# Will this change to a Trainium2 kernel pass its check?

The kernel runs 3 model parts in a row (retnet, t5enc, opt) on the 8 cores of one Trainium2 chip. It is written with Tile and Bass and kept as a source tree under src/, which a build step joins into one file. The check builds it, runs it in the instruction-level simulator with the race detector on, and compares the outputs with a reference. The source before the change passes.

## The change

~~~diff
--- a/src/schedule.py
+++ b/src/schedule.py
@@ -10,10 +10,10 @@
     ("retnet", "hold"), ("t5enc", "wk0"), ("retnet", "open_ffn m5 O3 X2 U0 X3 hold"), ("t5enc", "wk1 wq0"),
     ("retnet", "O4 H0 U1 X4 hold"), ("t5enc", "wq1"), ("retnet", "O5 H1 X5 hold close"),
     ("t5enc", "tiles load_gains wv0 wv1"),
-    ("retnet", "open_rows U2 D0 H2 U3 D1 H3 F0 U4 D2 hold"), ("t5enc", "bias0"),
-    ("retnet", "H4 F1 U5"), ("t5enc", "gains x0"), ("retnet", "H5 D3 hold"), ("t5enc", "bias1"),
-    ("retnet", "F2"), ("t5enc", "x1"), ("retnet", "D4 hold F3"), ("t5enc", "bias2 x2"), ("retnet", "D5 hold F4"),
-    ("t5enc", "bias3 kp0,0 qp0,0"), ("retnet", "F5 hold close"), ("t5enc", "r0 ke0,0 qe0,0 x3 k1,0 q1,0 load_up"),
+    ("retnet", "open_rows U2 D0 H2 U3 F0 D1 H3 U4 F1 D2 hold"), ("t5enc", "bias0"),
+    ("retnet", "H4 U5 F2"), ("t5enc", "gains x0"), ("retnet", "H5 D3 hold"), ("t5enc", "bias1 x1"),
+    ("retnet", "F3 D4 hold"), ("t5enc", "bias2 x2"), ("retnet", "F4 D5 hold"), ("t5enc", "bias3 kp0,0 qp0,0 r0"),
+    ("retnet", "F5 hold close"), ("t5enc", "ke0,0 qe0,0 x3 k1,0 q1,0 load_up"),
     ("retnet", "S0 S1 S2 S3"), ("t5enc", "x4 x5 load_out"), ("retnet", "S4 S5"), ("t5enc", "load_gate kp0,1 r1 ke0,1"),
 )
 keep_apart(
@@ -30,7 +30,7 @@
     ("opt", "table open late_consts"),
 )
 keep_apart(
-    t5enc_plan.PLACES, "wg wu x1all1 hidall gs us ge wd Rh x1res parts yp sums yown", opt_plan.PLACES,
+    t5enc_plan.PLACES, "wg wu x1all1 hidall gs gr ge wd Rh x1res parts yp sums yown", opt_plan.PLACES,
     "rows xn_full q0 k0 v0_first v0_last h res1 bias mask stats eps bn mv rstd first_gb first_gb32 vrow vcol own_gb")
 keep_apart(
     t5enc_plan.PLACES, "hidall wd parts yp sums yown late_rows", opt_plan.PLACES,
--- a/src/t5enc/down.py
+++ b/src/t5enc/down.py
@@ -37,7 +37,7 @@
     add_parts(L.nc, L.own_rows[:], L.sums[tt][:], L.parts[tt])
     L.next.give(L.rows_block, tt)
     L.output.store(tt, L.next.landing(tt))
-LATE_RANK = 60.0
+LATE_RANK = 0.0
 SLOTS = {"late": 2, "late_y": 2}
 def plan_late(L, plan):
     ops, last, arrived = [], None, {}
--- a/src/t5enc/ffn.py
+++ b/src/t5enc/ffn.py
@@ -16,11 +16,11 @@
 def hidden(L, half, j):
     nc = L.nc
     R = L.Rh[:, half * HALF : (half + 1) * HALF]
-    gs, ge, us = (L.tile(name, [P, HALF], F32) for name in ("gs", "ge", "us"))
+    gs, ge, gr = (L.tile(name, [P, HALF], F32) for name in ("gs", "ge", "gr"))
     nc.vector.tensor_tensor(out=gs[:], in0=L.gu[half, j, "g"].ps[:], in1=R, op=ALU.mult)
     nc.scalar.activation(ge[:], gs[:], ACT.Gelu_apprx_tanh)
-    nc.vector.tensor_tensor(out=us[:], in0=L.gu[half, j, "u"].ps[:], in1=R, op=ALU.mult)
+    nc.gpsimd.tensor_tensor(out=gr[:], in0=ge[:], in1=R, op=ALU.mult)
     own, sibling = (L.hidall[half][j][:, slot] for slot in range(2))
-    nc.vector.tensor_tensor(out=own, in0=us[:], in1=ge[:], op=ALU.mult)
+    nc.vector.tensor_tensor(out=own, in0=L.gu[half, j, "u"].ps[:], in1=gr[:], op=ALU.mult)
     L.hidden_block.pair(sibling, own, L.hidden_block.take(), L.hidden_block.take())
 
--- a/src/t5enc/plan.py
+++ b/src/t5enc/plan.py
@@ -17,7 +17,7 @@
         ("kT", 2 * PAIRS * T), ("qT", 2 * PAIRS * T), ("v", 2 * TT * OWN), ("Z", 2 * ZW, 4),
         ("SB", 4 * T, 3), ("P", 2 * T, 4), ("PT", 4 * TT * HALF, 2)),
     lay(R4,
-        ("hidall", 4 * HALF, 2 * FT), ("gs", 4 * HALF, 2), ("us", 4 * HALF, 2), ("ge", 4 * HALF, 2)),
+        ("hidall", 4 * HALF, 2 * FT), ("gs", 4 * HALF, 2), ("gr", 4 * HALF, 2), ("ge", 4 * HALF, 2)),
     lay(R4 + 45056, ("Rh", 4 * T)),
     lay(R5, ("wg", 2 * KT * FT * P)),
     lay(PROJ, ("wk", KT * OWN, 2), ("wq", KT * OWN, 2), ("wv", KT * OWN, 2)),
~~~

## Review

The change reorders schedule slots, sets LATE_RANK to 0.0, replaces tile us by gr and moves a multiply to GpSimd in src/t5enc/ffn.py. Which lines of src/ mention LATE_RANK, late_y, or the tiles us, gr, gs and ge?

~~~text
$ grep -rnE 'LATE_RANK|late_y|"us"|"gr"|"gs"|"ge"|\bus\b|\bgr\b|SLOTS' src
src/main.py:18:        opt = Opt(program, lambda plan: down.plan_late(t5enc, plan), down.SLOTS)
src/retnet/start_pe.py:54:    def _turn_x(self, gr, b):
src/retnet/start_pe.py:55:        L, cs = self.L, (2 * gr, 2 * gr + 1)
src/retnet/start_pe.py:57:            if part == gr and b0 <= b < b1:
src/retnet/start_pe.py:59:        out = L.xT[b][:, 2 * gr : 2 * gr + 2].rearrange("p c j t -> p (c j) t")
src/retnet/start_pe.py:60:        gains = L.gaT[:, 2 * gr : 2 * gr + 2, :].rearrange("p c j -> p (c j)")
src/retnet/start_pe.py:62:        self._turn((b, gr), pieces, self._scaled(out, GRANULE, gains), room=b + 1 if gr == 0 else None)
src/schedule.py:33:    t5enc_plan.PLACES, "wg wu x1all1 hidall gs us ge wd Rh x1res parts yp sums yown", opt_plan.PLACES,
src/common/planner.py:14:    def __init__(self, slots, rank_of=lambda name: 0.0, load_slack=20.0, keep_warm=lambda us: None):
src/opt/state.py:48:    def keep_warm(self, us):
src/opt/state.py:50:        for _ in range(int(us / (n * COL))):
src/t5enc/down.py:40:LATE_RANK = 60.0
src/t5enc/down.py:41:SLOTS = {"late": 2, "late_y": 2}
src/t5enc/down.py:45:        ops.append(plan.add(name, eng, dur, deps, emit, rank=LATE_RANK, **more))
src/t5enc/down.py:59:            evacs.append(add(f"Ee.0.{tt}.{i}", "ACT", 0.57, [last], evacuate, acquire=() if i else ("late_y",)))
src/t5enc/down.py:63:        there = add(f"net.E2.0.{tt}", "DMA", 1.3, [send], None, lat=3.5, release=[(evacs[0], "late_y")])
src/t5enc/plan.py:20:        ("hidall", 4 * HALF, 2 * FT), ("gs", 4 * HALF, 2), ("us", 4 * HALF, 2), ("ge", 4 * HALF, 2)),
src/t5enc/ffn.py:19:    gs, ge, us = (L.tile(name, [P, HALF], F32) for name in ("gs", "ge", "us"))
src/t5enc/ffn.py:22:    nc.vector.tensor_tensor(out=us[:], in0=L.gu[half, j, "u"].ps[:], in1=R, op=ALU.mult)
src/t5enc/ffn.py:24:    nc.vector.tensor_tensor(out=own, in0=us[:], in1=ge[:], op=ALU.mult)
~~~

The first grep put LATE_RANK at lines 40 and 45 of src/t5enc/down.py, and the tile us at line 33 of src/schedule.py. What does the whole of src/schedule.py order and keep apart?

~~~text
$ cat -n src/schedule.py | sed -n '1,48p'
1	from src.common.arena import banks_apart, keep_apart
2	from src.common.steps import run
3	from src.opt import plan as opt_plan
4	from src.opt import steps as opt
5	from src.retnet import plan as retnet_plan
6	from src.retnet import steps as retnet
7	from src.t5enc import plan as t5enc_plan
8	from src.t5enc import steps as t5enc
9	RETNET_TO_T5ENC = (
10	    ("retnet", "hold"), ("t5enc", "wk0"), ("retnet", "open_ffn m5 O3 X2 U0 X3 hold"), ("t5enc", "wk1 wq0"),
11	    ("retnet", "O4 H0 U1 X4 hold"), ("t5enc", "wq1"), ("retnet", "O5 H1 X5 hold close"),
12	    ("t5enc", "tiles load_gains wv0 wv1"),
13	    ("retnet", "open_rows U2 D0 H2 U3 D1 H3 F0 U4 D2 hold"), ("t5enc", "bias0"),
14	    ("retnet", "H4 F1 U5"), ("t5enc", "gains x0"), ("retnet", "H5 D3 hold"), ("t5enc", "bias1"),
15	    ("retnet", "F2"), ("t5enc", "x1"), ("retnet", "D4 hold F3"), ("t5enc", "bias2 x2"), ("retnet", "D5 hold F4"),
16	    ("t5enc", "bias3 kp0,0 qp0,0"), ("retnet", "F5 hold close"), ("t5enc", "r0 ke0,0 qe0,0 x3 k1,0 q1,0 load_up"),
17	    ("retnet", "S0 S1 S2 S3"), ("t5enc", "x4 x5 load_out"), ("retnet", "S4 S5"), ("t5enc", "load_gate kp0,1 r1 ke0,1"),
18	)
19	keep_apart(
20	    retnet_plan.PLACES, "hr parts yp wdn wdn3 x1 x1_early",
21	    t5enc_plan.PLACES, "x xs xT wk wq wv Z kT qT v junk ones flip gv gv2 gT gT2 ms rstd hi lo")
22	banks_apart(retnet_plan.SETS, "out", t5enc_plan.SETS, "turned acc")
23	T5ENC_TO_OPT = (
24	    ("opt", "tiles w_q w_k vectors w_v clear"), ("t5enc", "open_rows hid0,4 residuals gate1,0"),
25	    ("t5enc", "chain1,2 D0 spread1,3 D1"), ("opt", "columns0 columns1"),
26	    ("t5enc", "F0 D2 F1 up1,0 F2 gate1,1"), ("opt", "w_o"),
27	    ("t5enc", "hid1,0"), ("opt", "consts n0"), ("t5enc", "up1,1 gate1,2"), ("opt", "t0"), ("t5enc", "hid1,1"),
28	    ("opt", "n1"), ("t5enc", "up1,2 gate1,3"), ("opt", "t1"), ("t5enc", "hid1,2"), ("opt", "n2"),
29	    ("t5enc", "up1,3 gate1,4"), ("opt", "t2"), ("t5enc", "hid1,3 up1,4 hid1,4 close open_late close"),
30	    ("opt", "table open late_consts"),
31	)
32	keep_apart(
33	    t5enc_plan.PLACES, "wg wu x1all1 hidall gs us ge wd Rh x1res parts yp sums yown", opt_plan.PLACES,
34	    "rows xn_full q0 k0 v0_first v0_last h res1 bias mask stats eps bn mv rstd first_gb first_gb32 vrow vcol own_gb")
35	keep_apart(
36	    t5enc_plan.PLACES, "hidall wd parts yp sums yown late_rows", opt_plan.PLACES,
37	    "up0 q0 k0 v0_first v0_last o0_last h m mix hid res0 res1 q_t k_t0 v0 sm0 p0 pt0 h_src0 yp xn stats nmin rsum")
38	ORDER = (
39	    ("retnet", "begin"), ("retnet", retnet.ATTENTION),
40	    *RETNET_TO_T5ENC,
41	    ("t5enc", t5enc.ATTENTION), ("t5enc", t5enc.FFN),
42	    *T5ENC_TO_OPT,
43	    ("opt", "plan finish close"),
44	)
45	def trace(layers):
46	    steps = {"retnet": retnet.STEPS, "t5enc": t5enc.STEPS, "opt": opt.STEPS}
47	    for name, order in ORDER:
48	        run(layers[name], order, steps[name])
~~~

The change sets LATE_RANK in src/t5enc/down.py to 0.0. Which operations does plan_late add, on which engines, with which slots and dependencies?

~~~text
$ cat -n src/t5enc/down.py | sed -n '1,74p'
1	from src.common.hw import CORES, F32, OWN, P, PAIRS
2	from src.common.partial import PartialSum, add_parts
3	from src.t5enc.config import FT, TH, TT
4	def open_rows(L):
5	    L.parts = L.tiles("parts", [P, PAIRS - 1, 2, P])
6	    sems, readers = 2 * (TT + TH) + L.next.sems, L.next.readers
7	    L.rows_block = L.exchange.open([*L.next.tiles, *L.parts], sems=sems + readers, stream="rows", readers=readers)
8	    L.next.block = L.rows_block
9	def open_late(L):
10	    L.rows = dict(zip(range(TH, TT), L.tiles("late_rows", [P, CORES, OWN])))
11	    L.late_block = L.exchange.open([*L.rows.values()], sems=2 * (TT - TH), stream="late")
12	    L.late_block.all_ready([tile[:] for tile in L.rows.values()])
13	def residuals(L):
14	    L.sums = L.tiles("sums", [P, OWN], F32)
15	    for tt in range(0, TT, 2):
16	        x1 = L.bank("x1", [P, 2, 2, P], F32, "down")
17	        for i in range(2):
18	            for m in range(2):
19	                rows = L.x1res[:, m, (tt + i) * P : (tt + i + 1) * P]
20	                L.nc.tensor.matmul(x1[:, i, m, :], rows, L.ident[:], start=True, stop=True)
21	        for i in range(2):
22	            L.nc.vector.tensor_copy(L.sums[tt + i][:].rearrange("t (q m) -> t m q", m=2), x1[:, i])
23	def _partial(L, tt, at):
24	    half, i = divmod(tt, TH)
25	    rows = slice(i * P, (i + 1) * P)
26	    pair = lambda k, m: (L.hidall[half][k % FT][:, k // FT, rows], L.wd[k][:, :, m * P : (m + 1) * P])
27	    return PartialSum(L, "down", FT, pair, at)
28	def _scatter(L, tt, y):
29	    L.rows_block.scatter(L.parts[tt], y, slice(0, 2), L.rows_block.take(), L.rows_block.take())
30	def down(L, tt):
31	    total, y = _partial(L, tt, "down"), L.tile("yp", [P, PAIRS, 2, P])
32	    total.run()
33	    total.leave(y, L.sums[tt])
34	    _scatter(L, tt, y)
35	def finish(L, tt):
36	    L.own_rows = L.tile("yown", [P, OWN])
37	    add_parts(L.nc, L.own_rows[:], L.sums[tt][:], L.parts[tt])
38	    L.next.give(L.rows_block, tt)
39	    L.output.store(tt, L.next.landing(tt))
40	LATE_RANK = 60.0
41	SLOTS = {"late": 2, "late_y": 2}
42	def plan_late(L, plan):
43	    ops, last, arrived = [], None, {}
44	    def add(name, eng, dur, deps, emit, **more):
45	        ops.append(plan.add(name, eng, dur, deps, emit, rank=LATE_RANK, **more))
46	        return ops[-1]
47	    for tt in range(TH, TT):
48	        total, y, evacs, kept = _partial(L, tt, "late"), {}, [], []
49	        for i in range(2):
50	            for n in range(2):
51	                run = lambda total=total, i=i: total.sums[i].run(FT)
52	                deps = [last]
53	                last = add(f"E.0.{tt}.{i}{n}", "PE", FT * PAIRS * P / 1950, deps, run, acquire=() if n else ("late",))
54	                first = last if n == 0 else first
55	            def evacuate(tt=tt, total=total, i=i, y=y):
56	                if i == 0:
57	                    y[tt] = L.tile("yp", [P, PAIRS, 2, P])
58	                total.send_half(y[tt], i)
59	            evacs.append(add(f"Ee.0.{tt}.{i}", "ACT", 0.57, [last], evacuate, acquire=() if i else ("late_y",)))
60	            keep = lambda tt=tt, total=total, i=i: total.keep_half(L.sums[tt], i)
61	            kept.append(add(f"Ek.0.{tt}.{i}", "DVE", 0.3, [evacs[-1]], keep, release=[(first, "late")]))
62	        send = add(f"E2.0.{tt}", "POOL", 0.15, evacs, lambda tt=tt, y=y: _scatter(L, tt, y[tt]))
63	        there = add(f"net.E2.0.{tt}", "DMA", 1.3, [send], None, lat=3.5, release=[(evacs[0], "late_y")])
64	        out = lambda tt=tt: L.rows[tt][:, 0, :]
65	        sums = add(f"Ex.0.{tt}", "DVE", 1.3, [there, *kept], lambda tt=tt, out=out: add_parts(
66	            L.nc, out(tt), L.sums[tt][:], L.parts[tt]))
67	        collect = lambda tt=tt, out=out: L.late_block.to_rank0(L.rows[tt], out(tt), L.late_block.take())
68	        send = add(f"Eo.0.{tt}", "POOL", 0.15, [sums], collect)
69	        arrived[tt] = add(f"net.Eo.0.{tt}", "DMA", 1.2, [send], None, lat=3.0)
70	    def stores(behind):
71	        for tt, there in arrived.items():
72	            emit = lambda tt=tt: L.output.store(tt, L.rows[tt][:])
73	            plan.add(f"Es.0.{tt}", "SP", 0.6, [there, *behind], emit, lat=2.0)
74	    return ops, stores
~~~

The grep showed a slots argument at line 14 of src/common/planner.py. How does the planner use rank, slots and release when it orders operations?

~~~text
$ cat -n src/common/planner.py | sed -n '1,80p'
1	from src.common.order import after
2	class Op:
3	    def __init__(self, name, eng, dur, deps, emit, lat, acquire, release, rank):
4	        self.name, self.eng, self.dur, self.emit = name, eng, dur, emit
5	        self.deps, self.lat = deps, lat
6	        self.acquire, self.release, self.rank = acquire, release, rank
7	        self.tail = 0.0
8	        self.start = self.end = self.traced = None
9	        self.alone = False
10	class Plan:
11	    HOPS = {("PE", "PE"): 0.2, ("PE", "*"): 0.15, ("*", "PE"): 0.12, ("*", "POOL"): 0.15}
12	    IDLE = 1.5
13	    LOST = 0.7
14	    def __init__(self, slots, rank_of=lambda name: 0.0, load_slack=20.0, keep_warm=lambda us: None):
15	        self.ops, self.rank_of, self.load_slack, self.keep_warm = [], rank_of, load_slack, keep_warm
16	        self.before_warm = []
17	        self.slots = {pool: [0.0] * n for pool, n in slots.items()}
18	        self.taken = dict.fromkeys(slots, 0)
19	    def add(self, name, eng, dur, deps=(), emit=None, lat=0.0, acquire=(), release=(), rank=0.0):
20	        deps = [d for d in deps if d is not None]
21	        op = Op(name, eng, dur, deps, emit, lat, acquire, release, rank + self.rank_of(name))
22	        self.ops.append(op)
23	        return op
24	    def work(self, names, part):
25	        ops = [op for op in self.ops if op.eng == "PE" and op.name.startswith(names)]
26	        return ops[min(int(part * len(ops)), len(ops) - 1)]
27	    def _hop(self, a, b):
28	        if a.eng == b.eng:
29	            return 0.0 if a.eng == "PE" else 0.04
30	        for key in ((a.eng, b.eng), (a.eng, "*"), ("*", b.eng)):
31	            if key in self.HOPS:
32	                return self.HOPS[key]
33	        return 0.08
34	    def _tails(self):
35	        for op in reversed(self.ops):
36	            op.tail += op.dur + op.lat
37	            for dep in op.deps:
38	                dep.tail = max(dep.tail, op.tail + self._hop(dep, op))
39	    def order(self, window=0.03):
40	        self._tails()
41	        users = {op: [] for op in self.ops}
42	        missing = {}
43	        for op in self.ops:
44	            missing[op] = len(op.deps)
45	            for dep in op.deps:
46	                users[dep].append(op)
47	        free, held = {}, {}
48	        ready = {op: 0.0 for op in self.ops if not missing[op]}
49	        placed = []
50	        def slot_time(op):
51	            slots = [(self.slots[a], self.taken[a]) for a in op.acquire]
52	            return max((times[n % len(times)] for times, n in slots), default=0.0)
53	        while ready:
54	            best = {}
55	            for op, at in ready.items():
56	                start = max(at, free.get(op.eng, 0.0), slot_time(op))
57	                best.setdefault(op.eng, []).append((start, op))
58	            pick = None
59	            for cands in best.values():
60	                first = min(s for s, _ in cands)
61	                if first == float("inf"):
62	                    continue
63	                start, op = max(((s, o) for s, o in cands if s <= first + window), key=lambda c: c[1].tail + c[1].rank)
64	                if pick is None or start < pick[0]:
65	                    pick = (start, op)
66	            assert pick is not None, "the plan waits for a slot that nothing frees"
67	            start, op = pick
68	            op.start, op.end = start, start + op.dur
69	            free[op.eng] = op.end
70	            del ready[op]
71	            placed.append(op)
72	            for a in op.acquire:
73	                k = self.taken[a] % len(self.slots[a])
74	                self.taken[a] += 1
75	                self.slots[a][k] = float("inf")
76	                held[op, a] = k
77	            for taker, a in op.release:
78	                self.slots[a][held[taker, a]] = op.end + op.lat + 0.1
79	            for user in users[op]:
80	                missing[user] -= 1
~~~

The schedule imports the retnet steps, and of the retnet steps the change moves F steps. What does each retnet step emit, and what does hold do?

~~~text
$ cat -n src/retnet/steps.py | sed -n '1,59p'
1	from src.common.hw import CORES, P, PAIRS, U16
2	from src.common.partial import own_pair
3	from src.common.program import Layer
4	from src.common.steps import chain
5	from src.retnet import attention, ffn, outproj, project, start
6	from src.retnet.config import EARLY, H, NB, NE, X1_WORDS
7	from src.retnet.loads import load_later
8	from src.retnet.plan import PLACES, SETS
9	ATTENTION = """
10	open_mix load_later V0 G0 V1 G1 V2 G2 rope0 qa1 qb1 s0 fade0 qc1 pv0 ln0 qd1 rope1 gate0
11	qa2 qb2 qc2 M0 s1 fade1 qd2 pv1 ln1 rope2 gate1 qk3 T1 s2 fade2 later_factors rope3
12	v3 V3 pv2 ln2 gate2 m1 s3 fade3 g3 G3 M2 pv3 ln3 gate3
13	qa4 qb4 qc4 M3 qd4 rope4 v4 V4 s4 fade4 g4 G4 pv4 ln4
14	qk5 gate4 M4 rope5 O0 v5 V5 X0 O1 s5 fade5 g5 G5 X1
15	pv5 ln5 o2 gate5 r2 T5 close
16	"""
17	class RetNet(Layer):
18	    def __init__(self, program):
19	        super().__init__(program, "retnet", 0, PLACES, SETS)
20	        by_block = "v_ps g_ps qk_ps qk V sg st_ps pT mix_ps ln mixg mixT o_ps x1 x1b x1s x1r rs2 u_ps hid"
21	        for name in by_block.split():
22	            setattr(self, name, {})
23	def begin(L):
24	    start.constants(L)
25	    start.start_tiles(L)
26	    start.startup(L)
27	    start.share_x(L)
28	    project.row_factors(L)
29	    attention.fade_table(L)
30	    L.exchange.close()
31	def open_mix(L):
32	    own_pair(L)
33	    L.mr = L.tiles("mr", [P, H, NE, P])
34	    L.x1r.update(zip(EARLY, L.tiles("x1r_early", [P, CORES, X1_WORDS], U16)))
35	    L.mix_block = L.exchange.open([*L.mr, *L.x1r.values()], sems=NB + len(EARLY), stream="mix")
36	def open_ffn(L):
37	    later = [*L.tiles("x1r", [P, CORES, X1_WORDS], U16), L.tile("x1r5", [P, CORES, X1_WORDS], U16)]
38	    L.x1r.update(zip(range(len(EARLY), NB), later))
39	    L.hr = L.tiles("hr", [P, 2, NE, P])
40	    L.parts = L.tiles("parts", [P, PAIRS - 1, 2, P])
41	    L.ffn_block = L.exchange.open([*later, *L.hr, *L.parts], sems=2 * len(later) + 4 * NB, stream="ffn")
42	def open_rows(L):
43	    L.rows_block = L.exchange.open(L.next.tiles, sems=2 * NB, stream="rows")
44	def close(L):
45	    L.exchange.close()
46	STEPS = {
47	    "begin": begin, "open_mix": open_mix, "open_ffn": open_ffn, "open_rows": open_rows, "close": close,
48	    "load_later": load_later, "later_factors": project.later_factors,
49	    **{f"q{q}": project.qk_quarter(n) for n, q in enumerate("abcd")},
50	    "qk": chain(*map(project.qk_quarter, range(4))), "rope": project.rope,
51	    "v": project.project_v, "g": project.project_g, "V": project.evacuate_v, "G": project.evacuate_g,
52	    "s": attention.scores, "fade": attention.fade_scores, "pv": attention.values,
53	    "ln": attention.norm_stats, "gate": attention.norm_gate,
54	    "T": attention.turn_mix, "m": attention.share_mix, "M": chain(attention.turn_mix, attention.share_mix),
55	    "o": outproj.project_mix, "r": outproj.residual, "O": chain(outproj.project_mix, outproj.residual),
56	    "X": outproj.send_x1, "U": chain(ffn.second_rms, ffn.up_proj, ffn.gelu),
57	    "hold": lambda L: L.stream.hold(L.arrival),
58	    "H": chain(ffn.turn_hid, ffn.share_hid), "D": ffn.down_proj, "F": ffn.finish, "S": ffn.store,
59	}
~~~

The step table takes the H, F, U and D steps from src/retnet/ffn.py. Which tiles and PSUM slots do these steps take?

~~~text
$ cat -n src/retnet/ffn.py | sed -n '1,39p'
1	from src.common.exchange import rows
2	from src.common.hw import ACT, AXIS, BF, CORES, F32, P, PAIRS
3	from src.common.norms import mean_square, rsqrt_pow
4	from src.common.partial import PartialSum, add_parts
5	from src.common.pe import product, times_rows
6	from src.retnet.attention import turn_rows
7	from src.retnet.config import DV, EPS_RMS, NE, NJ
8	def second_rms(L, b):
9	    nc = L.nc
10	    ss, mse = (L.tile(n, [P, 1], F32) for n in ("ss2", "mse2"))
11	    sums = L.x1r[b][:, :, NJ * P :].bitcast(F32).rearrange("p c o -> p (c o)")
12	    nc.vector.reduce_sum(out=ss[:], in_=sums, axis=AXIS.X)
13	    mean_square(nc, mse[:], ss[:], EPS_RMS)
14	    L.rs2[b] = L.tile("rs2", [P, 1], F32)
15	    rsqrt_pow(nc, L.rs2[b][:], mse[:], L.minus_half)
16	def up_proj(L, b):
17	    x1 = lambda c, j: L.x1r[b][:, c, j * P : (j + 1) * P].bitcast(BF)
18	    pairs = [(x1(c, j), L.wup[:, c, j, :]) for c in range(CORES) for j in range(NJ)]
19	    L.u_ps[b] = product(L, "u", [P, DV], pairs, "up")
20	def gelu(L, b):
21	    L.hid[b] = L.tile("hid", [P, DV])
22	    times_rows(L.nc, L.hid[b][:], L.u_ps[b][:], L.rs2[b][:], ACT.Gelu_apprx_tanh)
23	def turn_hid(L, b):
24	    turn_rows(L, L.hr[b][:, 0], L.hid[b], "hidden")
25	def share_hid(L, b):
26	    own, sibling = (rows(L.hr[b][:, slot]) for slot in range(2))
27	    L.arrival = L.ffn_block.pair(sibling, own, L.ffn_block.take(), L.ffn_block.take())
28	def down_proj(L, b):
29	    pair = lambda k, i: (L.hr[b][:, k // NE, k % NE, :], L.wdn[k][:, :, i * P : (i + 1) * P])
30	    total = PartialSum(L, "d", NE, pair, "out")
31	    total.run()
32	    y = L.tile("yp", [P, PAIRS, 2, P])
33	    total.leave(y, L.x1[b])
34	    L.arrival = L.ffn_block.scatter(L.parts[b], y, slice(0, 2), L.ffn_block.take(), L.ffn_block.take())
35	def finish(L, b):
36	    add_parts(L.nc, L.next.own(b), L.x1[b][:], L.parts[b])
37	    L.arrival = L.next.give(L.rows_block, b)
38	def store(L, b):
39	    L.output.store(b, L.next.landing(b))
~~~

The grep put the us tile at line 20 of src/t5enc/plan.py, where the change renames it gr. Where does this file place each t5enc tile?

~~~text
$ cat -n src/t5enc/plan.py | sed -n '1,37p'
1	from src.common.arena import lay, plan
2	from src.common.floor import CONSTANTS, R1, R2, R3, R4, R5, R6, R7
3	from src.common.hw import CORES, D, KT, OWN, P
4	from src.t5enc.config import FT, HALF, PAIRS, T, TH, TT, ZW
5	ALL_HALF = 2 * CORES * HALF
6	ROWS = 2 * D
7	PROJ = R5 + 20480
8	OWNED = R7 + 8256
9	PLACES = plan(
10	    lay(R1, ("x", TT * ROWS)),
11	    lay(R1, ("mixall", PAIRS * ALL_HALF, 2)),
12	    lay(R1, ("parts", 6 * OWN, TT), ("yp", D, 2), ("sums", 4 * OWN, TT), ("yown", 2 * OWN, 2)),
13	    lay(R2, ("xT", 2 * KT * T)),
14	    lay(R2, ("wd", CORES * FT * OWN, 2)),
15	    lay(R3, ("wu", 2 * KT * FT * P)),
16	    lay(R4,
17	        ("kT", 2 * PAIRS * T), ("qT", 2 * PAIRS * T), ("v", 2 * TT * OWN), ("Z", 2 * ZW, 4),
18	        ("SB", 4 * T, 3), ("P", 2 * T, 4), ("PT", 4 * TT * HALF, 2)),
19	    lay(R4,
20	        ("hidall", 4 * HALF, 2 * FT), ("gs", 4 * HALF, 2), ("us", 4 * HALF, 2), ("ge", 4 * HALF, 2)),
21	    lay(R4 + 45056, ("Rh", 4 * T)),
22	    lay(R5, ("wg", 2 * KT * FT * P)),
23	    lay(PROJ, ("wk", KT * OWN, 2), ("wq", KT * OWN, 2), ("wv", KT * OWN, 2)),
24	    lay(PROJ, ("x1all1", 2 * ALL_HALF)),
25	    lay(R6, ("x1all0", 2 * ALL_HALF)),
26	    lay(R5 + 32768, ("late_rows", ROWS, TT - TH)),
27	    lay(R7, ("junk", ROWS)),
28	    lay(R7, ("wo", 2 * KT * OWN)),
29	    lay(OWNED, ("xs", 2 * TT * OWN), ("x1res", 4 * T), ("mix", 2 * PAIRS * T), ("x1g", 4 * T), ("R", 4 * T)),
30	    lay(OWNED + 12288, ("ssall1", 4 * HALF)),
31	    lay(OWNED + 15360,
32	        ("sq", 2 * HALF, 2), ("flip", 2 * P), ("ones", 2 * P), ("gT", 4 * KT), ("gT2", 32), ("gv", 2 * P),
33	        ("gv2", 2 * OWN), ("ms", 32, 2), ("rstd", 32), ("newton", 32, 3), ("rstdh", 32), ("hi", 32, 2),
34	        ("lo", 32, 2), ("ssown", 4 * HALF), ("ssall0", 4 * HALF), ("nmax", 32, 4), ("rsum", 32, 4)),
35	    within=(0, CONSTANTS),
36	)
37	SETS = {"acc": (7, 6), "turned": (4, 5), "R": (3, 2), "down": (4, 5, 6, 7), "late": (3, 4)}
~~~

The files showed the places and the planner's use of rank. In src/t5enc/ffn.py, which banks do gate and up take, and how do they meet hidden?

~~~text
$ cat -n src/t5enc/ffn.py | sed -n '1,25p'
1	from src.common.hw import ACT, ALU, CORES, F32, P
2	from src.common.pe import Sum
3	from src.t5enc.config import FT, HALF
4	def _gate_or_up(L, half, j, which, parts):
5	    for part in parts or (0, 1):
6	        if part == 0:
7	            weights = {"g": L.wg, "u": L.wu}[which]
8	            pair = lambda m, r: (weights[:, 2 * r + m, j::FT], L.x1all[half][:, m, r, :])
9	            bank = 2 * j % 4 + "gu".index(which)
10	            L.gu[half, j, which] = Sum(L, which, [P, HALF], 2 * CORES, lambda i: pair(*divmod(i, CORES)), bank)
11	        L.gu[half, j, which].run(CORES)
12	def gate(L, half, j, *parts):
13	    _gate_or_up(L, half, j, "g", parts)
14	def up(L, half, j, *parts):
15	    _gate_or_up(L, half, j, "u", parts)
16	def hidden(L, half, j):
17	    nc = L.nc
18	    R = L.Rh[:, half * HALF : (half + 1) * HALF]
19	    gs, ge, us = (L.tile(name, [P, HALF], F32) for name in ("gs", "ge", "us"))
20	    nc.vector.tensor_tensor(out=gs[:], in0=L.gu[half, j, "g"].ps[:], in1=R, op=ALU.mult)
21	    nc.scalar.activation(ge[:], gs[:], ACT.Gelu_apprx_tanh)
22	    nc.vector.tensor_tensor(out=us[:], in0=L.gu[half, j, "u"].ps[:], in1=R, op=ALU.mult)
23	    own, sibling = (L.hidall[half][j][:, slot] for slot in range(2))
24	    nc.vector.tensor_tensor(out=own, in0=us[:], in1=ge[:], op=ALU.mult)
25	    L.hidden_block.pair(sibling, own, L.hidden_block.take(), L.hidden_block.take())
~~~

A hazard: late tiles (hidall, wd, yp, parts, sums, late_rows) overwritten by opt tiles. How does src/opt/steps.py order late operations?

~~~text
$ cat -n src/opt/steps.py | sed -n '1,70p'
1	from src.common.hw import CORES, P
2	from src.common.order import seen_by_sync
3	from src.opt import loads, norm, state
4	from src.opt.attention import attention
5	from src.opt.config import CHUNKS, LAYERS, READERS, WINDOWS
6	from src.opt.mlp import down, up
7	from src.opt.net import Net
8	from src.opt.outproj import out_proj
9	from src.opt.qkv import qkv
10	from src.opt.sums import combine
11	def store(L, c, n, arrived):
12	    dst = L.output.out[c * P : (c + 1) * P, :].rearrange("t (b q i f) -> t i q b f", b=2, q=CORES // 2, i=2)[:, n]
13	    src = L.h[c][:].rearrange("p s (q b) i f -> p (s q) b i f", b=2)[:, :, :, n]
14	    emit = lambda: [L.output.copy(dst[:, :, b], src[:, :, b], engine) for b, engine in enumerate(("sync", "scalar"))]
15	    L.plan.add(f"store.1.{c}.{n}", "SP", 0.6, [arrived], emit, lat=2.0)
16	def see_what_is_over(L, op):
17	    emit = lambda: seen_by_sync(L.tc, L.exchange.counted, L.stream.counted)
18	    L.plan.add("seen", "SP", 3.0, [op], emit)
19	def make_plan(L):
20	    w, prev = L.w, [None] * CHUNKS
21	    guests, stores = L.guests(L.plan)
22	    L.plan.before_warm = [op for op in guests if op.eng == "DVE"]
23	    users = L.users
24	    before = {
25	        ("up", 0): lambda k: (),
26	        ("down", 0): lambda k: users["q k k o".split()[k // 4], 0] if 4 <= k else (),
27	        ("qkvo", 1): lambda k: [*users["v", 0], *guests],
28	        ("up", 1): lambda k: [*users["o", 0], *guests, *users["down", 0]],
29	        ("down", 1): lambda k: users["up", 0],
30	    }
31	    h_ready = [[]] * CHUNKS
32	    for layer in range(LAYERS):
33	        if layer:
34	            names, start, end = WINDOWS["qkvo", 1]
35	            for n, key in enumerate("qkvo"):
36	                window = [start + (end - start) * k / 4 for k in (n, n + 1)]
37	                w[key, layer].plan((names, *window), before["qkvo", 1])
38	        done = [qkv(L, layer, c, h_ready[c]) for c in range(CHUNKS)]
39	        w["up", layer].plan(WINDOWS["up", layer], before["up", layer])
40	        mixed = [attention(L, layer, c, done) for c in range(CHUNKS)]
41	        post = [out_proj(L, layer, c, mixed[c], prev[c]) for c in range(CHUNKS)]
42	        hids = [up(L, layer, c, post[c][0]) for c in range(CHUNKS)]
43	        w["down", layer].plan(WINDOWS["down", layer], before["down", layer])
44	        if layer == 0:
45	            stores(hids[0][0][-1:])
46	        if layer:
47	            see_what_is_over(L, hids[-1][0][-1])
48	        partials = [down(L, layer, c, hids[c], post[c][1]) for c in range(CHUNKS)]
49	        sums = [combine(L, layer, c, *partials[c]) for c in range(CHUNKS)]
50	        h_ready, prev = [gathered for gathered, _ in sums], [biased for _, biased in sums]
51	    for c in range(CHUNKS):
52	        for n, arrived in enumerate(sums[c][0]):
53	            store(L, c, n, arrived)
54	def open_block(L):
55	    L.block = L.exchange.open(L.received(), sems=READERS + 30, stream="opt", readers=READERS)
56	def run_plan(L):
57	    L.net = Net(L.plan, L.entry.block, L.block)
58	    make_plan(L)
59	    L.plan.trace(L.tc)
60	def finish(L):
61	    L.exchange.finish()
62	    seen_by_sync(L.tc, L.exchange.counted, L.stream.counted)
63	STEPS = {
64	    "tiles": lambda L: L.allocate(), "clear": state.clear_stats, "consts": state.constants, "late_consts": state.late_constants,
65	    "vectors": loads.load_vectors, "columns": state.turn_vectors,
66	    **{f"w_{key}": lambda L, key=key: L.w[key, 0].load_now() for key in "qkvo"},
67	    "open": open_block, "close": lambda L: L.exchange.close(), "finish": finish,
68	    "table": lambda L: L.nc.scalar.preload_act_table_set("natural_log_exp_and_others"),
69	    "n": norm.normalize, "t": norm.turn_first, "plan": run_plan,
70	}
~~~

The opt steps showed the qkvo1 and up1 loads waiting for the guests. The second and third keep_apart lists compare t5enc places with opt places. In src/opt/plan.py, where does each opt tile lie?

~~~text
$ cat -n src/opt/plan.py | sed -n '1,33p'
1	from src.common.arena import lay, plan
2	from src.common.floor import CONSTANTS, R1, R2, R3, R4, R5, R6, R7
3	from src.common.hw import CORES, D, KT, OWN, P
4	from src.opt.config import CHUNKS, HT, OWN_NORMS, T
5	REGION = 2 * KT * 4 * OWN
6	QUARTER = 2 * KT * OWN
7	PLACES = plan(
8	    lay(R1, ("qkvo1", REGION), ("sm1", 4 * T, 3), ("p1", 2 * T, 4), ("pt1", 4 * T, 2), ("h_src1", 4 * P, CHUNKS)),
9	    lay(R1 + 20480, ("v0_first", QUARTER // 2)),
10	    lay(R2 + 20480,
11	        ("o0_last", QUARTER // 2), ("hid", 4 * HT * P, CHUNKS), ("m", 12 * P, CHUNKS), ("mix", 8 * P, CHUNKS)),
12	    lay(R3 + 20480, ("v0_last", QUARTER // 2)),
13	    lay(R3 + 20480, ("k_t1", 4 * T), ("v1", 2 * CHUNKS * OWN)),
14	    lay(R4,
15	        ("up1", REGION), ("h", 2 * D, CHUNKS), ("k_t0", 4 * T), ("v0", 2 * CHUNKS * OWN), ("bias", 8 * OWN),
16	        ("q_t", 4 * P, CHUNKS), ("mask", 4 * T), ("nmin", 32, 12), ("rsum", 32, 12)),
17	    lay(R4, ("o0_first", QUARTER // 2)),
18	    lay(R4 + 15360, ("sm0", 4 * T, 3), ("p0", 2 * T, 4), ("h_src0", 4 * P, CHUNKS), ("k0", QUARTER)),
19	    lay(R5, ("up0", REGION)),
20	    lay(R5, ("down1", REGION)),
21	    lay(R5 + REGION, ("xn_full", 2 * D, 2), ("rows", 2 * D, CHUNKS), ("q0", QUARTER), ("pt0", 4 * T, 2)),
22	    lay(R6 + 4096, ("down0", REGION // 2)),
23	    lay(R7 + 12288,
24	        ("res0", 4 * OWN, CHUNKS), ("stats", 128 * CORES, CHUNKS), ("yp", D, 2), ("xn", 2 * OWN, CHUNKS),
25	        ("res1", 4 * OWN, CHUNKS), ("tot", 128, 9), ("sc", 32, 9), ("stat", 128, CHUNKS), ("stat_t", 128, CHUNKS),
26	        ("first_gb", 4 * KT), ("first_gb32", 8 * KT), ("eps", 32), ("bn", 96, CHUNKS), ("mv", 32, CHUNKS),
27	        ("rstd", 32, CHUNKS), ("vrow", 2 * P, 2), ("vcol", 128, 2), ("own_gb", 8 * len(OWN_NORMS)),
28	        ("own_gb32", 16 * len(OWN_NORMS))),
29	    within=(0, CONSTANTS),
30	)
31	SETS = {"acc": (0, 1, 2), "s": (5, 6), "t": (7,), "first": (4, 5, 6, 7), "warm": (4,)}
32	ROTATING = {"sm": 3, "p": 4, "pt": 2, "yp": 2, "acc": len(SETS["acc"]), "s": 1, "t": 1}
33	assert all(PLACES[f"{name}{layer}"].slots == ROTATING[name] for name in ("sm", "p", "pt") for layer in range(2))
~~~

The places use the floors R1 to R7, OWN, D and CHUNKS, whose values were not printed. What values do the floor, hw and config files print, and which other source lines run a tensor_tensor on gpsimd?

~~~text
$ grep -rnE '^(R1, |R[1-7] =|CONSTANTS|CORES|D, |D =|OWN|P, |P =|KT|PAIR|T, |T =|FT|TH|TT|HALF|CHUNKS|HT|LAYERS|WINDOWS|SLOW|READERS|LOAD|VECTORS|ZW)|^    \("(qkvo|up|down)", [01]\): *\(|gpsimd\.[a-z_]*tensor|gpsimd\.(tensor|scalar)|R7' src
src/retnet/config.py:2:T, H, DK, DV = 768, 8, 256, 512
src/retnet/start.py:16:    nc.gpsimd.tensor_scalar_max(L.gap[:], L.gap[:], 0.0)
src/retnet/plan.py:2:from src.common.floor import CONSTANTS, R1, R3, R7
src/retnet/plan.py:11:LATE = R7 - 5952
src/retnet/plan.py:32:    lay(R7, ("x1r_early", X1, 2), ("xs", 2 * NB * OWN), ("wdn3", BLOCK_T), ("x1_early", 4 * OWN, 2)),
src/retnet/plan.py:33:    lay(R7 + 17472, ("fade", 4 * NB * P), ("sg", 2 * DV, 3)),
src/retnet/plan.py:34:    lay(R7 + 23616,
src/retnet/attention.py:32:    nc.gpsimd.tensor_tensor(out=shift[:], in0=negm[:], in1=rstd[:], op=ALU.mult)
src/common/floor.py:1:R1 = 0
src/common/floor.py:2:R2 = 24576
src/common/floor.py:3:R3 = 49152
src/common/floor.py:4:R4 = 73728
src/common/floor.py:5:R5 = 128000
src/common/floor.py:6:R6 = 168960
src/common/floor.py:7:R7 = 181248
src/common/floor.py:8:CONSTANTS = 212544
src/common/norms.py:15:    return nc.gpsimd.tensor_tensor(out=out, in0=x, in1=half, op=ALU.pow)
src/common/hw.py:2:P = 128
src/common/hw.py:3:CORES = 8
src/common/hw.py:4:PAIRS = CORES // 2
src/common/hw.py:5:D = 2048
src/common/hw.py:6:OWN = D // CORES
src/common/hw.py:7:KT = D // P
src/common/hw.py:8:PAIR = OWN // P
src/build.py:155:LOADED = {}
src/opt/norm.py:17:    nc.gpsimd.tensor_tensor(L.res[1][c][:], x[:, bass.ds(own, OWN)], L.bias[:, 0, :], op=ALU.add)
src/opt/config.py:2:T = 384
src/opt/config.py:4:LAYERS = 2
src/opt/config.py:5:CHUNKS = T // P
src/opt/config.py:6:HT = HID // P
src/opt/config.py:9:WINDOWS = {
src/opt/config.py:11:    ("up", 1): ("D.0.2.", 0.75, 1.0), ("down", 1): ("V.1.2.", 0.0, 1.0),
src/opt/config.py:13:READERS = 5
src/opt/config.py:14:SLOW_LOADS = 4
src/opt/config.py:15:LOAD_SLACK = 20.0
src/opt/config.py:17:OWN_NORMS = ((1, 0), (0, 1), (1, 1))
src/opt/config.py:18:VECTORS = ((0, "b_q", 2), (0, "b_k", 2), (1, "b_v", 2), (1, "b_up", HT))
src/opt/plan.py:2:from src.common.floor import CONSTANTS, R1, R2, R3, R4, R5, R6, R7
src/opt/plan.py:23:    lay(R7 + 12288,
src/t5enc/config.py:3:T = 768
(50 lines in all)
~~~

A closed point: late_rows ends at R5 + 32768 + 12288 = 173056, exactly R6 + 4096, where down0 begins. The new Pool reader of Rh and ge meets k_t0 at R4 + 45056 and h_src0 at R4 + 23040. Open: Ee.0.5.1 has no dependency on Ee.0.5.0, which alone sets y and takes late_y. In src/opt/config.py, which windows hold the loads that compete with net.E2.0.3 on the DMA engine?

~~~text
$ cat -n src/opt/config.py | sed -n '1,26p'
1	from src.common.hw import CORES, D, OWN, P
2	T = 384
3	HID = 8192 // CORES
4	LAYERS = 2
5	CHUNKS = T // P
6	HT = HID // P
7	COL = 1 / 1950
8	EPS = 1e-05
9	WINDOWS = {
10	    ("up", 0): None, ("down", 0): ("U.0.0.", 0.0, 0.9), ("qkvo", 1): ("D.0.", 0.0, 0.1),
11	    ("up", 1): ("D.0.2.", 0.75, 1.0), ("down", 1): ("V.1.2.", 0.0, 1.0),
12	}
13	READERS = 5
14	SLOW_LOADS = 4
15	LOAD_SLACK = 20.0
16	MASKED = 1e30
17	OWN_NORMS = ((1, 0), (0, 1), (1, 1))
18	VECTORS = ((0, "b_q", 2), (0, "b_k", 2), (1, "b_v", 2), (1, "b_up", HT))
19	def own_base(rank):
20	    return (rank % 2) * (D // 2) + (rank // 2) * OWN
21	def input_shard_spec():
22	    rank, owner = ("core_a", "core_b", "hbm"), ("hbm", "core_a", "core_b")
23	    spec = {name: (None, None, rank) for name in ("w_q", "w_k", "w_v", "w_up")}
24	    spec |= {name: (None, rank) for name in ("b_q", "b_k", "b_v", "b_up")}
25	    spec |= {name: (None, owner) for name in ("b_o", "g_m", "b_m", "b_down")}
26	    return spec | {**dict.fromkeys(("w_o", "w_down"), (None, ("core_a", "core_b"), "hbm"))}
~~~

WINDOWS hold down0 loads behind U.0.0 work and leave up0 unheld, so net.E2.0.3 likely lands before Ee.0.5.1. That h_src0 and k_t0 wait for Pool reads of ge and Rh stays open. Does the changed kernel pass?

## Verdict

1. The change moves retnet F0 to F4 earlier and r0 ahead of F5, lowers LATE_RANK to 0.0, and forms gr = ge * R on GpSimd.
2. Schedule: each F still follows its D, the holds behind D2 to D5 see the same D arrivals as before, and the hold behind F5 sees that of F5, as before. Closed.
3. hidden: gr takes the place of us, GpSimd reads SBUF operands, and src/retnet/attention.py line 32 already multiplies there. The final product on DVE needs gr. gate1,2 and up1,2 follow hid1,0 in src/schedule.py, so banks 0 and 1 are read first.
4. Shared bytes: Rh meets k_t0 at R4 + 45056, and ge meets h_src0 at R4 + 23040. Emission puts the plan after hid1,4; Tile's tracking was not read. Open, likely ordered.
5. Late work: the qkvo1 and up1 loads depend on the guests. late_rows ends at 173056, where down0 starts. Closed.
6. The risk that weighs most: Ee.0.5.1 has no dependency on Ee.0.5.0, which alone creates y and may wait for late_y. The slot is freed by net.E2.0.3, likely in time, since down0 loads wait for U.0.0. Open, judged small.

Forecast: passes.

## The check

~~~text
tile_stack_retnet_t5enc_opt.py: 51 modules, 2463 lines
Relative error of output 0 in the simulator: 4.563e-03
Relative error of output 1 in the simulator: 6.300e-03
Relative error of output 2 in the simulator: 7.929e-03
1 passed
~~~

## What the pass rests on

The changed kernel passed, with relative errors up to 7.929e-03. The change moves r0 to stand behind qp0,0 and ahead of F5, so its order behind x2 matters. In src/common/norms.py, what do mean_square and square_sum read and write?

~~~text
$ cat -n src/common/norms.py | sed -n '1,33p'
1	from src.common.hw import ACT, ALU, D, F32, I32
2	def square_sum(nc, junk, src, total, scale=1.0):
3	    return nc.scalar.activation(junk, src, ACT.Square, scale=scale, accum_out=total)
4	def mean_square(nc, out, sums, eps, factor=1.0 / D):
5	    return nc.vector.tensor_scalar(out=out, in0=sums, scalar1=factor, scalar2=eps, op0=ALU.mult, op1=ALU.add)
6	def row_moments(nc, window, names, src):
7	    stats = window.tile(names[0], [src.shape[0], nc.vector.BN_STATS_DIM], F32)
8	    nc.vector.bn_stats(out=stats[:], in_=src)
9	    moments = window.tile(names[1], [src.shape[0], nc.vector.BN_AGGR_DIM], F32)
10	    nc.vector.bn_aggr(out=moments[:], in_=stats[:])
11	    return moments
12	def rsqrt_pow(nc, out, x, minus_half):
13	    n = out.shape[1]
14	    half = minus_half[:, 0:n] if n <= minus_half.shape[1] else minus_half[:, 0:1].to_broadcast([out.shape[0], n])
15	    return nc.gpsimd.tensor_tensor(out=out, in0=x, in1=half, op=ALU.pow)
16	def rsqrt_exp(nc, out, x, eps, scale=1.0):
17	    yield lambda: nc.scalar.activation(out, x, ACT.Ln, bias=eps, scale=scale)
18	    yield lambda: nc.scalar.activation(out, out, ACT.Exp, scale=-0.5)
19	def rsqrt_newton(nc, window, name, x, out):
20	    shape = [x.shape[0], x.shape[1]]
21	    half = window.tile(name, shape, I32, slot=0)
22	    nc.vector.tensor_scalar(out=half[:], in0=x.bitcast(I32), scalar1=1, scalar2=None, op0=ALU.arith_shift_right)
23	    nc.vector.tensor_scalar(
24	        out=out.bitcast(I32), in0=half[:], scalar1=-1.0, scalar2=1597463007.0, op0=ALU.mult, op1=ALU.add)
25	    root, t = (window.tile(name, shape, F32, slot=i) for i in (1, 2))
26	    for _ in range(3):
27	        nc.vector.tensor_tensor(out=root[:], in0=out, in1=x, op=ALU.mult)
28	        nc.vector.scalar_tensor_tensor(out=t[:], in0=root[:], scalar=-0.5, in1=out, op0=ALU.mult, op1=ALU.mult)
29	        nc.vector.scalar_tensor_tensor(out=out, in0=t[:], scalar=1.5, in1=out, op0=ALU.add, op1=ALU.mult)
30	    return out
31	def split(nc, hi, lo, x):
32	    nc.vector.tensor_copy(hi, x)
33	    return nc.vector.tensor_tensor(out=lo, in0=x, in1=hi, op=ALU.subtract)
~~~

Which lines of the library speak of uninitialized or conflicting reads?

~~~text
$ grep -rnE 'ninitialized|potentially conflicting|never written|not been written|unwritten|before (any|it is|being) writ' lib/concourse
(library or docs, not printed)
~~~

GpSimd now multiplies ge by R from SBUF, while the u product in PSUM is left to DVE in src/t5enc/ffn.py. Which lines of docs/ say which engines may reach PSUM?

~~~text
$ grep -rnE '([Gg]p[Ss]imd|GPSIMD|Pool).{0,80}PSUM|PSUM.{0,80}([Gg]p[Ss]imd|GPSIMD|Pool)' docs
(library or docs, not printed)
~~~

The lines showed mean_square reading the sums it is given, and that GpSimd has no PSUM port. The change chiefly advances F steps, each bounded by the arrival of its own D step in parts. If F1 loses that bound by standing ahead of D1, does the kernel fail, and with which message?

The change moves F0 to F4 forward, each still behind its own D step. In src/retnet/ffn.py, D1 scatters into parts[1], and the arrival it registers is what makes the DVE additions of F1 (add_parts) wait for the bytes of the other cores. With F1 ahead of D1 no arrival is registered before those additions, so DVE reads parts[1] while its bytes are unwritten or still hold an earlier retnet tensor from the same region. The kernel should stop in the simulator with a bad read on a parts tile.

~~~diff
--- a/src/schedule.py
+++ b/src/schedule.py
@@ -10,7 +10,7 @@
     ("retnet", "hold"), ("t5enc", "wk0"), ("retnet", "open_ffn m5 O3 X2 U0 X3 hold"), ("t5enc", "wk1 wq0"),
     ("retnet", "O4 H0 U1 X4 hold"), ("t5enc", "wq1"), ("retnet", "O5 H1 X5 hold close"),
     ("t5enc", "tiles load_gains wv0 wv1"),
-    ("retnet", "open_rows U2 D0 H2 U3 F0 D1 H3 U4 F1 D2 hold"), ("t5enc", "bias0"),
+    ("retnet", "open_rows U2 D0 H2 U3 F0 F1 D1 H3 U4 D2 hold"), ("t5enc", "bias0"),
     ("retnet", "H4 U5 F2"), ("t5enc", "gains x0"), ("retnet", "H5 D3 hold"), ("t5enc", "bias1 x1"),
     ("retnet", "F3 D4 hold"), ("t5enc", "bias2 x2"), ("retnet", "F4 D5 hold"), ("t5enc", "bias3 kp0,0 qp0,0 r0"),
     ("retnet", "F5 hold close"), ("t5enc", "ke0,0 qe0,0 x3 k1,0 q1,0 load_up"),
~~~

Bad read: the build likely succeeds, and the simulator should stop on a DVE tensor_tensor of add_parts in F1, reading parts[1] bytes that are uninitialized or last written through another tensor.

~~~text
tile_stack_retnet_t5enc_opt.py: 51 modules, 2463 lines
E   concourse.bass_interp.WorkerFailure: Worker process crashed during simulation: 1 (exit code 1), 3 (exit code 1), 5 (exit code 1)
E   Worker 1 raised RuntimeError: Attempt to read data for sbuf tensor parts_223_1591 (id: 185) accessed memory that's potentially conflicting with
E     - wk_34_144 (debug: Some(OpDebugInfo(OpDebugInfoData { op_name: None, tensorizer_id: None, filename: Some("tile_stack_retnet_t5enc_opt.py"), lineno: Some(85), bass_funcname: Some("common_arena__Window.tile"), kernel_name: Some("test_tile_stack_retnet_t5enc_opt:timed_kernel"), 
E    [len(self.mem_ids) = 724]
E   caused by RuntimeError: in instruction I-2469: OpDebugInfo(OpDebugInfoData { op_name: None, tensorizer_id: None, filename: Some("tile_stack_retnet_t5enc_opt.py"), lineno: Some(904), bass_funcname: Some("common_partial__add_parts"), kernel_name: Some("test_tile_stack_retnet_t5enc_opt:timed_kernel"), 
E   (The other workers' errors are in this exception's `raised`, and on stderr.)
1 failed
~~~

## Why

In src/schedule.py the passing change moves retnet F0 to F4 forward, yet each F still stands behind the D step of its own block. In src/retnet/ffn.py, D scatters into parts[b] and sets the arrival, and F's add_parts then reads parts[b]. With F1 moved ahead of D1, worker 1 stopped in add_parts: the bytes of a parts tile were potentially conflicting with wk, a bad read rather than a report of the race detector. That run bears out this one order; the GpSimd product gr, LATE_RANK 0.0 and the move of r0 passed only together with the rest and are not isolated. In these runs, F1 ahead of D1 failed on a parts tile, while each F behind its own D held, before the change and after it.

Read before the verdict: src/schedule.py:1-48, src/t5enc/down.py:1-74, src/common/planner.py:1-80, src/retnet/steps.py:1-59, src/retnet/ffn.py:1-39, src/t5enc/plan.py:1-37, src/t5enc/ffn.py:1-25, src/opt/steps.py:1-70, src/opt/plan.py:1-33, src/opt/config.py:1-26.
